# Will this change to a Trainium2 kernel pass its check?

The kernel runs 3 model parts in a row (pe, gru, lumina) on the 8 cores of one Trainium2 chip. It is written with Tile and Bass and kept as a source tree under src/, which a build step joins into one file. The check builds it, runs it in the instruction-level simulator with the race detector on, and compares the outputs with a reference. The source before the change passes.

## The change

~~~diff
--- a/src/gru/drive.py
+++ b/src/gru/drive.py
@@ -1,6 +1,6 @@
 from src.gru import config as c
 R, Z, N = 0, 1, 2
-BLOCK, BANKS = 384, (0, 1, 2, 3, 4, 7)
+BLOCK, BANKS = 384, (0, 1, 2, 5, 7, 3)
 def rows(g):
     return slice(32 * g, 32 * g + 32)
 def selectors(nc, t, k, s):
@@ -13,9 +13,8 @@
     if b == 0:
         for ticket in tk["w_in"]:
             stream.need(pe, ticket)
-    if b in (3, 4):
+    if b == 5:
         s.hm.wait(pe, 1)
-        s.hl.wait(pe, 2)
     at = BLOCK * b
     out = a.bank(BANKS[b], BLOCK, rows=slice(0, 96))
     for q in range(c.K):
--- a/src/gru/load.py
+++ b/src/gru/load.py
@@ -13,18 +13,18 @@
     k["w_back"] = chunked(ins["gru_w_back"], t["w_back"], stream, sp)
     k["gw_o"] = chunked(ins["gru_w_o"], t["gw_o"], stream, sp)
     return k
+def first(nc, t, ins, stream):
+    sp = nc.sync
+    return {"gh0": [stream.load(sp, t["gh0"][32 * g : 32 * g + 16, :], ins["gru_h0"][:, c.W * g : c.W * g + c.W]) for g in range(c.FOLD)],
+            "gb": [stream.load(sp, t["gdrz"][96:97, :], ins["gru_b_in"][0:1536].partition_broadcast(1)),
+                   stream.load(sp, t["gdn"][96:97, :], ins["gru_b_in"][1536:2304].partition_broadcast(1))]}
 def small(nc, t, ins, stream):
     sp = nc.sync
-    k = {"gh0": [stream.load(sp, t["gh0"][32 * g : 32 * g + 16, :], ins["gru_h0"][:, c.W * g : c.W * g + c.W]) for g in range(c.FOLD)]}
-    k["gb_o"] = [stream.load(sp, t["gb_o"][:, :], ins["gru_b_o"][:].partition_broadcast(64))]
-    k["gb_ol"] = []
+    k = {"gb_o": [stream.load(sp, t["gb_o"][:, :], ins["gru_b_o"][:].partition_broadcast(64))], "gb_ol": []}
     for g in range(4):
         at = c.OUT_W * (g % 2)
         k["gb_ol"].append(stream.load(sp, t["gb_ol"][32 * g : 32 * g + 32, :], ins["gru_b_o"][at : at + c.OUT_W].partition_broadcast(32)))
     return k
 def last_rows(nc, t, stream):
     return [stream.load(nc.sync, t["gxl"][32 * g : 32 * g + 32, :], t["y_g"][64:96, c.OUT_W * (g % 2) : c.OUT_W * (g % 2) + c.OUT_W]) for g in range(4)]
-def bias(nc, t, ins, stream):
-    return {"gb": [stream.load(nc.sync, t["gdrz"][96:97, :], ins["gru_b_in"][0:1536].partition_broadcast(1)),
-                   stream.load(nc.sync, t["gdn"][96:97, :], ins["gru_b_in"][1536:2304].partition_broadcast(1))]}
 
--- a/src/gru/plan.py
+++ b/src/gru/plan.py
@@ -8,7 +8,7 @@
     "gxT": ("D", 38656, (128, 8, 96), BF),
     "gsel": ("D", 40192, (97, 6, 32), BF),
     "gdrz": ("D", 55296, (97, 1536), BF),
-    "gdn": ("D", 19456, (97, 768), BF),
+    "gdn": ("D", 25600, (97, 768), BF),
     "gh": ("D", 40960, (128, 192), F32),
     "gh0": ("D", 41728, (128, 192), BF),
     "gzh": ("D", 42112, (128, 192), BF),
--- a/src/gru/section.py
+++ b/src/gru/section.py
@@ -13,11 +13,12 @@
     done = {}
     a.used.clear()
     with tc.tile_critical(name="gru", done=done):
-        tk |= load.bias(nc, t, ins, stream)
         tk["gxl"] = load.last_rows(nc, t, stream)
         e = iter(range(mlp.M))
+        for b in range(3):
+            drive.all_rows(nc, a, t, s, stream, tk, b)
         drive.first_state(nc, a, t, k, s, stream, tk)
-        for b in range(6):
+        for b in range(3, 6):
             drive.all_rows(nc, a, t, s, stream, tk, b)
         down_e(nc, a, t, s, e, 5)
         for gate in (0, 2, 1):
--- a/src/pe/mlp_section.py
+++ b/src/pe/mlp_section.py
@@ -10,13 +10,14 @@
     done = {}
     a.used.clear()
     with tc.tile_critical(name="pe_mlp", done=done):
+        row = stream.load(nc.sync, t["modrow"][:, :], every.rearrange("r o (c p) -> (r o c) p", p=128))
         s.gm.wait(nc.sync, 1)
-        tk |= gru_load.small(nc, t, ins, stream)
-        row = stream.load(nc.sync, t["modrow"][:, :], every.rearrange("r o (c p) -> (r o c) p", p=128))
+        tk |= gru_load.first(nc, t, ins, stream)
         s.up.wait(nc.sync, mlp.M // 2)
         tk |= gru_load.w_in(nc, t, ins, stream)
         s.up.wait(nc.sync, mlp.M)
         tk |= gru_load.weights(nc, t, ins, stream)
+        tk |= gru_load.small(nc, t, ins, stream)
         for m in range(mlp.M):
             mlp.up(nc, a, t, s, stream, tk, m)
             if m == 24:
--- a/src/schedule.py
+++ b/src/schedule.py
@@ -34,19 +34,21 @@
         tk = front.section(tc, a, t, k, ins, stream)
         tc.no_sync_barrier()
         load.own_rows(nc, t, ins)
+        pid = nc.sync.partition_id()
         attention_true_max.again(tc, a, t, k)
-        return tk
-    tk = exchange.scatter(tc, [(t["recv"][:, :, :], t["send"][:, :, :])], body=before_mix)
+        return tk, (pid, nc.scalar.partition_id())
+    tk, (pid, pid_act) = exchange.scatter(tc, [(t["recv"][:, :, :], t["send"][:, :, :])], body=before_mix)
     back.section(tc, a, t, k, ins, stream, tk)
     every = mod.gather(tc, t)
     mlp_section.section(tc, a, t, k, ins, stream, tk, every)
     tc.no_sync_barrier()
-    pid, pid_act = nc.sync.partition_id(), nc.scalar.partition_id()
     y0, y1 = pe_out.buffers(nc), gru_out.buffer(nc)
     to_first(tc, pe_out.sends_g(t, y0[0]), [y0[0][:, :]], "y0")
     tc.no_sync_barrier()
-    exchange.gather(tc, t["hn_all"][:, :, :, :], t["hn_own"][:, :, :], "R p q i -> S p R q i", hold=True,
-                    body=lambda: gru_section.section(tc, a, t, k, ins, stream, tk, every))
+    def before_norm():
+        tc.no_sync_barrier()
+        gru_section.section(tc, a, t, k, ins, stream, tk, every)
+    exchange.gather(tc, t["hn_all"][:, :, :, :], t["hn_own"][:, :, :], "R p q i -> S p R q i", hold=True, body=before_norm)
     tc.no_sync_barrier()
     to_first(tc, pe_out.sends_e(t, y0[1]) + gru_out.sends(t, y1), [y0[1][:, :], y1[:, :]], "y1")
     flag = l_true_max.load_flag(nc, t)
~~~

## Review

The change moves gdn, changes the list of PSUM banks, drops a wait on s.hl and moves loads. Which files make up the source tree, so that the placement, semaphore and queue definitions can be found?

~~~text
$ wc -l src/*
     1 src/NAME
   206 src/build.py
    50 src/common/arena.py
    15 src/common/attend.py
    51 src/common/consts.py
    22 src/common/exchange.py
    18 src/common/first.py
    17 src/common/norm.py
     4 src/common/order.py
    13 src/common/rope.py
    45 src/common/sems.py
    23 src/common/stream.py
    15 src/common/turns.py
     4 src/common/warm.py
     4 src/gru/config.py
    52 src/gru/drive.py
    29 src/gru/load.py
    49 src/gru/out.py
    27 src/gru/plan.py
    79 src/gru/recur.py
    93 src/gru/section.py
    40 src/lumina/attention.py
    34 src/lumina/attention_true_max.py
    26 src/lumina/bound.py
     6 src/lumina/config.py
    37 src/lumina/fold.py
    41 src/lumina/ln.py
    44 src/lumina/load.py
    49 src/lumina/mlp.py
    41 src/lumina/mod.py
     9 src/lumina/out.py
    72 src/lumina/plan.py
    28 src/lumina/proj.py
    68 src/lumina/qkv.py
    90 src/lumina/sections.py
    20 src/lumina/tables.py
     8 src/main.py
    94 src/pe/attention.py
    50 src/pe/attention_true_max.py
    49 src/pe/back.py
     9 src/pe/config.py
   119 src/pe/front.py
    62 src/pe/ln_a.py
    94 src/pe/ln_m.py
    42 src/pe/load.py
    63 src/pe/mlp.py
    47 src/pe/mlp_section.py
    13 src/pe/out.py
    65 src/pe/plan.py
    37 src/pe/proj.py
   122 src/pe/qkv.py
    64 src/schedule.py
  2360 total
~~~

The list shows src/gru/drive.py with 52 lines and src/gru/plan.py with 27 among the files. What does src/gru/drive.py wait for in each block of all_rows, and which banks and tiles do first_state and all_rows touch?

~~~text
$ cat -n src/gru/drive.py | sed -n '1,52p'
1	from src.gru import config as c
2	R, Z, N = 0, 1, 2
3	BLOCK, BANKS = 384, (0, 1, 2, 3, 4, 7)
4	def rows(g):
5	    return slice(32 * g, 32 * g + 32)
6	def selectors(nc, t, k, s):
7	    s.se.up(nc.vector.memset(t["gsel"][:, :, :], 0.0))
8	    s.se.wait(nc.vector, 1)
9	    nc.vector.memset(t["gsel"][96:97, :, :], 1.0)
10	    s.se.up(nc.vector.tensor_copy(t["gsel"][0:96, :, 0:16], k.ident[0:96, 0:96].rearrange("p (t i) -> p t i", t=c.STEPS)))
11	def all_rows(nc, a, t, s, stream, tk, b):
12	    pe = nc.tensor
13	    if b == 0:
14	        for ticket in tk["w_in"]:
15	            stream.need(pe, ticket)
16	    if b in (3, 4):
17	        s.hm.wait(pe, 1)
18	        s.hl.wait(pe, 2)
19	    at = BLOCK * b
20	    out = a.bank(BANKS[b], BLOCK, rows=slice(0, 96))
21	    for q in range(c.K):
22	        last = pe.matmul(out, lhsT=t["gxT"][:, q, :], rhs=t["w_in"][:, q, at : at + BLOCK], start=q == 0, stop=q == c.K - 1)
23	    s.pb.up(last)
24	def driven(t, at, w):
25	    return t["gdrz"][:, at : at + w] if at < 1536 else t["gdn"][:, at - 1536 : at - 1536 + w]
26	def store_all(nc, a, t, s, b):
27	    src, out = a.bank(BANKS[b], BLOCK, rows=slice(0, 96)), driven(t, BLOCK * b, BLOCK)[0:96]
28	    if b % 2:
29	        s.pb.wait(nc.scalar, b + 1)
30	        s.da.up(nc.scalar.copy(out, src))
31	    else:
32	        s.pb.wait(nc.vector, b + 1)
33	        s.dv.up(nc.vector.tensor_copy(out, src))
34	def share(nc, a, t, s, stream, tk, step, gate):
35	    pe = nc.tensor
36	    for ticket in tk["gb"]:
37	        stream.need(pe, ticket)
38	    (s.r, s.z, s.t2)[gate].wait(pe, step)
39	    s.dv.wait(pe, gate + 1)
40	    s.da.wait(pe, gate + 1)
41	    for g in range(c.FOLD):
42	        pe.matmul(a.bank(gate, c.W, rows(g)), lhsT=t["gsel"][:, step, :], rhs=driven(t, c.D * gate + c.W * g, c.W), start=True, stop=gate == 2, skip_group_check=True)
43	def first_state(nc, a, t, k, s, stream, tk):
44	    for ticket in tk["gh0"]:
45	        stream.need(nc.tensor, ticket)
46	    s.h.wait(nc.tensor, 1)
47	    s.pt.up(turn(nc, a, t["gh0"], k, True, True))
48	def turn(nc, a, part, k, start, stop):
49	    nc.tensor.matmul(a.bank(3, 128), lhsT=part[:, 0:128], rhs=k.ident, start=start, stop=stop, skip_group_check=True)
50	    for half in range(2):
51	        last = nc.tensor.matmul(a.bank(4, 128, rows=slice(64 * half, 64 * half + 64)), lhsT=part[:, 128:192], rhs=k.ident, start=start, stop=stop, skip_group_check=True)
52	    return last
~~~

The file list gives src/gru/plan.py as 27 lines, and the change moves gdn there from 19456 to 25600. Which tiles of region D have offsets and sizes that overlap the new gdn range?

~~~text
$ cat -n src/gru/plan.py | sed -n '1,27p'
1	from src.common.arena import BF, F32
2	PLAN = {
3	    "w_in": ("B", 0, (128, 6, 2304), BF),
4	    "w_back": ("B", 27648, (128, 6, 2304), BF),
5	    "gw_o": ("B", 55296, (128, 6, 768), BF),
6	    "gtr": ("D", 27136, (128, 6, 64), BF),
7	    "gb_ol": ("D", 27904, (128, 384), BF),
8	    "gxT": ("D", 38656, (128, 8, 96), BF),
9	    "gsel": ("D", 40192, (97, 6, 32), BF),
10	    "gdrz": ("D", 55296, (97, 1536), BF),
11	    "gdn": ("D", 19456, (97, 768), BF),
12	    "gh": ("D", 40960, (128, 192), F32),
13	    "gh0": ("D", 41728, (128, 192), BF),
14	    "gzh": ("D", 42112, (128, 192), BF),
15	    "gon": ("D", 42496, (128, 192), BF),
16	    "ghT": ("D", 43008, (128, 6, 6, 32), BF),
17	    "gr": ("D", 45312, (128, 192), F32),
18	    "gz": ("D", 46080, (128, 192), F32),
19	    "gt": ("D", 49152, (128, 192), F32),
20	    "gn": ("D", 49920, (128, 192), F32),
21	    "glast": ("D", 50688, (128, 6, 32), BF),
22	    "gb_o": ("D", 51200, (64, 768), BF),
23	    "gom": ("D", 58368, (128, 192), F32),
24	    "gyp": ("D", 61440, (64, 768), BF),
25	    "gxl": ("D", 62976, (128, 384), BF),
26	    "gyl": ("D", 14336, (128, 384), BF),
27	}
~~~

The file list gives src/gru/section.py as 93 lines, and the change reorders the blocks there around first_state. In what order do the engines run in the section?

~~~text
$ cat -n src/gru/section.py | sed -n '1,80p'
1	from src.common.sems import Sems, close
2	from src.common.warm import warm
3	from src.gru import config as c
4	from src.gru import drive, load, out, recur
5	from src.lumina import fold, ln
6	from src.lumina import load as l_load
7	from src.pe import mlp
8	FREES = (5, 11, 17, 19)
9	def section(tc, a, t, k, ins, stream, tk, every):
10	    nc = tc.nc
11	    s = Sems(tc, "g", own="ho fin", pe="pb pt pr pz pn pe pl dn fm ht bt", act="r z n hl da", dve="dv h t1 t2 zh om on hm yp yl fy y st fi fo hr",
12	             pool="kp rs rv rp")
13	    done = {}
14	    a.used.clear()
15	    with tc.tile_critical(name="gru", done=done):
16	        tk |= load.bias(nc, t, ins, stream)
17	        tk["gxl"] = load.last_rows(nc, t, stream)
18	        e = iter(range(mlp.M))
19	        drive.first_state(nc, a, t, k, s, stream, tk)
20	        for b in range(6):
21	            drive.all_rows(nc, a, t, s, stream, tk, b)
22	        down_e(nc, a, t, s, e, 5)
23	        for gate in (0, 2, 1):
24	            drive.share(nc, a, t, s, stream, tk, 0, gate)
25	        for step in range(c.STEPS):
26	            for gate in (0, 2, 1):
27	                recur.state_share(nc, a, t, s, stream, tk, step, gate)
28	            if step + 1 < c.STEPS:
29	                drive.share(nc, a, t, s, stream, tk, step + 1, 0)
30	                down_e(nc, a, t, s, e, 1)
31	                drive.share(nc, a, t, s, stream, tk, step + 1, 2)
32	            else:
33	                out.early(nc, a, t, s, stream, tk)
34	            recur.turn_state(nc, a, t, k, s, step, "zh")
35	            if step + 1 < c.STEPS:
36	                drive.share(nc, a, t, s, stream, tk, step + 1, 1)
37	            recur.turn_state(nc, a, t, k, s, step, "on")
38	            down_e(nc, a, t, s, e, 2 if step + 1 < c.STEPS else 0)
39	        out.last(nc, a, t, s)
40	        s.pb.wait(nc.sync, 6)
41	        tk |= l_load.gate_up(nc, t, ins, stream)
42	        tk["lw_o"] = []
43	        for part in range(3):
44	            s.dn.wait(nc.sync, part + 1)
45	            tk["lw_o"] += l_load.w_o(nc, t, ins, stream, part)
46	        s.dn.wait(nc.sync, 4)
47	        tk |= l_load.rows(nc, t, every, stream)
48	        recur.store_rest(nc, a, t, s, 0)
49	        for b in (1, 3, 5):
50	            drive.store_all(nc, a, t, s, b)
51	        for step in range(c.STEPS):
52	            recur.gates(nc, a, t, s, step)
53	            recur.store_rest(nc, a, t, s, step + 1)
54	        for ticket in tk["gh0"]:
55	            stream.need(nc.vector, ticket)
56	        s.h.up(nc.vector.tensor_copy(t["gh"][:, :], t["gh0"][:, :]))
57	        recur.store_main(nc, a, t, s, 0)
58	        for b in (0, 2, 4):
59	            drive.store_all(nc, a, t, s, b)
60	        for step in range(c.STEPS):
61	            recur.products(nc, a, t, s, step)
62	            recur.store_main(nc, a, t, s, step + 1)
63	        out.add_last(nc, a, t, s)
64	        s.yl.wait(nc.vector, 1)
65	        ln.stats(nc, t, s, t["gyl"][:, :])
66	        out.add_early(nc, a, t, s)
67	        down_e(nc, a, t, s, e, 5)
68	        ln.mix(nc, a, t, k, s, 2)
69	        ln.unmix(nc, a, t, s, 2)
70	        for n in range(1, 6):
71	            recur.keep(nc, t, s, n)
72	        out.residuals(nc, t, s, stream, tk)
73	        ln.rstd(nc, t, k, s)
74	        ln.normalize_first(nc, t, s)
75	        down_e(nc, a, t, s, e, 5)
76	        ln.transpose(nc, a, t, k, s, t["lh1"], 2, 3)
77	        ln.store(nc, a, t, s, t["hn_own"][:, :, :], 2, 3)
78	        down_e(nc, a, t, s, e, mlp.M)
79	        s.z.wait(nc.tensor, c.STEPS)
80	        s.dn.up(mlp.spread_e(nc, a, t, stream, tk))
~~~

The three reads show gdn now spanning 25600 to 27136 (768 x 2 bytes), with gtr beginning at 27136, block 5 in bank 3 where turn writes, and blocks 3 and 4 in banks 5 and 7 with no wait. The hazards are banks 5 and 7 against other writers or readers, bank 3 against store_main, and the missing hl wait. Which banks do the lines of src/gru/recur.py touch?

~~~text
$ cat -n src/gru/recur.py | sed -n '1,79p'
1	from concourse import mybir
2	from src.gru import config as c
3	from src.gru.drive import N, R, Z, rows, turn
4	AF = mybir.ActivationFunctionType
5	ALU = mybir.AluOpType
6	def state_share(nc, a, t, s, stream, tk, step, gate):
7	    pe = nc.tensor
8	    if step == 0 and gate == 0:
9	        for ticket in tk["w_back"]:
10	            stream.need(pe, ticket)
11	    if gate == 0:
12	        s.hm.wait(pe, step + 1)
13	        s.hl.wait(pe, 2 * step + 2)
14	    at = c.D * gate
15	    for q in range(c.K):
16	        for g in range(c.FOLD):
17	            out = a.bank(gate, c.W, rows(g), at=c.W if gate == 2 else 0)
18	            last = pe.matmul(out, lhsT=t["ghT"][:, step, q, :], rhs=t["w_back"][:, q, at + c.W * g : at + c.W * g + c.W],
19	                             start=gate == 2 and q == 0, stop=q == c.K - 1, skip_group_check=True)
20	    (s.pr, s.pz, s.pn)[gate].up(last)
21	def gates(nc, a, t, s, step):
22	    s.pr.wait(nc.scalar, step + 1)
23	    s.t1.wait(nc.scalar, step)
24	    s.r.up(nc.scalar.activation(t["gr"][:, :], a.bank(R, c.W), AF.Sigmoid))
25	    s.pz.wait(nc.scalar, step + 1)
26	    s.om.wait(nc.scalar, step)
27	    s.z.up(nc.scalar.activation(t["gz"][:, :], a.bank(Z, c.W), AF.Sigmoid))
28	    s.t2.wait(nc.scalar, step + 1)
29	    s.on.wait(nc.scalar, step)
30	    s.n.up(nc.scalar.activation(t["gn"][:, :], t["gt"][:, :], AF.Tanh))
31	def products(nc, a, t, s, step):
32	    v = nc.vector
33	    s.r.wait(v, step + 1)
34	    s.pn.wait(v, step + 1)
35	    s.n.wait(v, step)
36	    s.t1.up(v.tensor_tensor(out=t["gt"][:, :], in0=a.bank(N, c.W, at=c.W), in1=t["gr"][:, :], op=ALU.mult))
37	    s.t1.wait(v, step + 1)
38	    s.t2.up(v.tensor_tensor(out=t["gt"][:, :], in0=a.bank(N, c.W), in1=t["gt"][:, :], op=ALU.add))
39	    s.z.wait(v, step + 1)
40	    s.h.wait(v, step + 1)
41	    s.pt.wait(v, step + 1)
42	    s.zh.up(v.tensor_tensor(out=t["gzh"][:, :], in0=t["gz"][:, :], in1=t["gh"][:, :], op=ALU.mult))
43	    s.om.up(v.tensor_scalar(t["gom"][:, :], t["gz"][:, :], -1.0, 1.0, ALU.mult, ALU.add))
44	    s.n.wait(v, step + 1)
45	    s.om.wait(v, step + 1)
46	    s.on.up(v.tensor_tensor(out=t["gon"][:, :], in0=t["gom"][:, :], in1=t["gn"][:, :], op=ALU.mult))
47	def turn_state(nc, a, t, k, s, step, which):
48	    if which == "zh":
49	        s.zh.wait(nc.tensor, step + 1)
50	        turn(nc, a, t["gzh"], k, True, False)
51	    else:
52	        s.on.wait(nc.tensor, step + 1)
53	        s.pt.up(turn(nc, a, t["gon"], k, False, True))
54	def cut(x):
55	    return x.rearrange("p (g i) -> p g i", g=c.FOLD)
56	def store_main(nc, a, t, s, n):
57	    s.pt.wait(nc.vector, n + 1)
58	    if n < c.STEPS:
59	        s.hm.up(nc.vector.tensor_copy(t["ghT"][:, n, 0:4, :], cut(a.bank(3, 128))))
60	        if n:
61	            s.on.wait(nc.vector, n)
62	            s.h.up(nc.vector.tensor_tensor(out=t["gh"][:, :], in0=t["gzh"][:, :], in1=t["gon"][:, :], op=ALU.add))
63	    else:
64	        s.hm.up(nc.vector.tensor_copy(t["glast"][:, 0:4, 16:32], cut(a.bank(3, 128))[:, :, 0:16]))
65	def store_rest(nc, a, t, s, n):
66	    s.pt.wait(nc.scalar, n + 1)
67	    for half in range(2):
68	        p = slice(64 * half, 64 * half + 64)
69	        src = cut(a.bank(4, 128, rows=p))[:, half::2, :]
70	        if n < c.STEPS:
71	            s.hl.up(nc.scalar.copy(t["ghT"][p, n, 4:6, :], src))
72	        else:
73	            s.hl.up(nc.scalar.copy(t["glast"][p, 4:6, 16:32], src[:, :, 0:16]))
74	def keep(nc, t, s, n):
75	    s.hm.wait(nc.gpsimd, n + 1)
76	    s.hl.wait(nc.gpsimd, 2 * n + 2)
77	    src = t["ghT"][:, n, :, 0:16]
78	    out = t["gtr"][:, :, 16 * n - 16 : 16 * n] if n < 5 else t["glast"][:, :, 0:16]
79	    s.kp.up(nc.gpsimd.tensor_copy(out, src))
~~~

The file list gives src/pe/mlp.py as 63 lines and src/gru/section.py imports it for mlp.M and spread_e. Which banks and tiles do its functions use, in particular banks 5 and 7, and what does it wait for?

~~~text
$ cat -n src/pe/mlp.py | sed -n '1,63p'
1	from concourse import mybir
2	from src.pe import config as c
3	AF = mybir.ActivationFunctionType
4	ALU = mybir.AluOpType
5	M = c.HIDDEN // 128
6	UP_BANKS = (0, 1, 4, 5)
7	CHUNKS = (6, 7, 0, 1, 2, 3, 4, 5)
8	def up(nc, a, t, s, stream, tk, m):
9	    pe = nc.tensor
10	    half, at = m // 16, 128 * (m % 16)
11	    if m % 16 == 0:
12	        for ticket in tk["w_up", half]:
13	            stream.need(pe, ticket)
14	    s.ge.wait(pe, m - 3)
15	    ps = a.bank(UP_BANKS[m % 4], 160)
16	    for ch in range(c.K):
17	        last = pe.matmul(ps, lhsT=t[f"w_up{half}"][:, ch, at : at + 128], rhs=t["h2T"][:, ch, :], start=ch == 0, stop=ch == c.K - 1)
18	    s.up.up(last)
19	def gelu(nc, a, t, s, m):
20	    s.up.wait(nc.scalar, m + 1)
21	    s.ge.up(nc.scalar.activation(t["hid"][:, m, :], a.bank(UP_BANKS[m % 4], 160), AF.Gelu_apprx_tanh, bias=t["vec"][:, 16 + m : 17 + m]))
22	def down_g(nc, a, t, s, stream, tk, i):
23	    ch = CHUNKS[i]
24	    s.yt.wait(nc.tensor, i - 1)
25	    out = g_part(a, i)
26	    for m in range(M):
27	        s.ge.wait(nc.tensor, m + 1)
28	        stream.need(nc.tensor, tk["w_down"][m // 4])
29	        last = nc.tensor.matmul(out, lhsT=t["w_down"][:, m, 128 * ch : 128 * ch + 128], rhs=t["hid"][:, m, 0:96], start=m == 0, stop=m == M - 1, skip_group_check=True)
30	    s.dn.up(last)
31	def g_part(a, i):
32	    return a.bank(2 + i % 2, 96, at=96 * (i // 2))
33	def finish_g(nc, a, t, s, i):
34	    ch = CHUNKS[i]
35	    s.dn.wait(nc.vector, i + 1)
36	    s.xm.wait(nc.vector, 2)
37	    s.yt.up(nc.vector.scalar_tensor_tensor(t["gxT"][:, ch, :], g_part(a, i), t["vec"][:, 48 + ch : 49 + ch], t["xT"][:, ch, :], ALU.mult, ALU.add))
38	def turn_back(nc, a, t, k, s, which):
39	    s.ge.wait(nc.tensor, M)
40	    for i in which:
41	        ch = CHUNKS[i]
42	        s.yt.wait(nc.tensor, i + 1)
43	        last = nc.tensor.transpose(a.bank_bf(4, 128, rows=slice(0, 96), at=128 * ch), t["gxT"][:, ch, :], k.ident)
44	    s.yr.up(last)
45	def store_rows(nc, a, t, s):
46	    s.yr.wait(nc.scalar, s.yr.count())
47	    s.y.up(nc.scalar.copy(t["y_g"][:, :], a.bank_bf(4, 1024, rows=slice(0, 96))))
48	def down_e(nc, a, t, i):
49	    for n in range(2):
50	        last = nc.tensor.matmul(a.bank(6, rows=slice(64 * n, 64 * n + 64)), lhsT=t["hid"][:, i, 96:160], rhs=t["w_down"][:, i, 512 * n : 512 * n + 512], start=i == 0, stop=False, skip_group_check=True)
51	    return last
52	def spread_e(nc, a, t, stream, tk):
53	    for ticket in (tk["row"]["ls_m"], tk["row"]["b_down"]):
54	        stream.need(nc.tensor, ticket)
55	    for x, bank in (("b_down", 6), ("ls_m", 1)):
56	        for n in range(2):
57	            last = nc.tensor.matmul(a.bank(bank, rows=slice(64 * n, 64 * n + 64)), lhsT=t["ones"][0:1, 0:64], rhs=t[x][:, 512 * n : 512 * n + 512], start=bank == 1, stop=True, skip_group_check=True)
58	    return last
59	def finish_e(nc, a, t, s):
60	    v = nc.vector
61	    s.fy.wait(v, s.fy.up(v.tensor_copy(t["tmp_e"][:, :], a.bank(1))))
62	    s.fy.wait(v, s.fy.up(v.tensor_tensor(out=t["tmp_e"][:, :], in0=a.bank(6), in1=t["tmp_e"][:, :], op=ALU.mult)))
63	    s.y.up(v.tensor_tensor(out=t["y_e"][:, :], in0=t["xb_e"][:, :], in1=t["tmp_e"][:, :], op=ALU.add))
~~~

The change reorders loads in src/pe/mlp_section.py, placing the modrow load ahead of the gm wait and gru_load.first behind it. What stands in the whole section, and which tiles does it use?

~~~text
$ cat -n src/pe/mlp_section.py | sed -n '1,47p'
1	from src.common.sems import Sems, close
2	from src.gru import drive
3	from src.gru import load as gru_load
4	from src.lumina import bound, fold, mod, tables
5	from src.lumina import load as l_load
6	from src.pe import ln_m, mlp
7	def section(tc, a, t, k, ins, stream, tk, every):
8	    nc = tc.nc
9	    s = Sems(tc, "pm", own="ge yt y fin", pe="mt gt lt lp up dn yr", pool="ld", dve="mc lf lw lc se gm xm lq ls lb lf2")
10	    done = {}
11	    a.used.clear()
12	    with tc.tile_critical(name="pe_mlp", done=done):
13	        s.gm.wait(nc.sync, 1)
14	        tk |= gru_load.small(nc, t, ins, stream)
15	        row = stream.load(nc.sync, t["modrow"][:, :], every.rearrange("r o (c p) -> (r o c) p", p=128))
16	        s.up.wait(nc.sync, mlp.M // 2)
17	        tk |= gru_load.w_in(nc, t, ins, stream)
18	        s.up.wait(nc.sync, mlp.M)
19	        tk |= gru_load.weights(nc, t, ins, stream)
20	        for m in range(mlp.M):
21	            mlp.up(nc, a, t, s, stream, tk, m)
22	            if m == 24:
23	                tables.transpose(nc, a, t, k, s)
24	        s.ge.wait(nc.tensor, mlp.M - 3)
25	        fold.head_vectors(nc, a, t, k, s, stream, tk)
26	        bound.spread(nc, a, t, s)
27	        mod.columns(nc, a, t, k, s, stream, row)
28	        s.lc.wait(nc.tensor, 1)
29	        for i in range(8):
30	            mlp.down_g(nc, a, t, s, stream, tk, i)
31	        mlp.turn_back(nc, a, t, k, s, range(8))
32	        for m in range(mlp.M):
33	            mlp.gelu(nc, a, t, s, m)
34	        mlp.store_rows(nc, a, t, s)
35	        tables.duplicate(nc, t, s, stream, tk)
36	        s.gm.up(nc.vector.memset(t["gh0"][:, :], 0.0))
37	        ln_m.residual(nc, a, t, s)
38	        bound.squares(nc, t, s, stream, tk)
39	        tables.store(nc, a, t, s)
40	        mod.store_columns(nc, a, t, s)
41	        fold.store_gains(nc, a, t, s)
42	        bound.store(nc, a, t, s)
43	        drive.selectors(nc, t, k, s)
44	        for i in range(8):
45	            fold.projections(nc, t, s, stream, tk, range(2 * i, 2 * i + 2))
46	            mlp.finish_g(nc, a, t, s, i)
47	        close(nc, a, s, done, "dve act pe pool", [(s.ge, ["hid"]), (s.yt, ["gxT"]), (s.y, ["y_g", 2])], [every])
~~~

The change moves the gru bias loads into gru_load.first and gdn to 25600, so lifetimes of the tiles of region D decide much. Which tiles of src/pe/plan.py lie in region D across 25600 to 27136, 55296 to 58368 and 41728 to 42112?

~~~text
$ cat -n src/pe/plan.py | sed -n '1,65p'
1	from src.common.arena import BF, F32, I32
2	PLAN = {
3	    "x": ("A", 0, (128, 10, 1024), BF),
4	    "hT": ("A", 20480, (128, 8, 1280), BF),
5	    "wraw": ("A", 40960, (128, 3, 8, 128), BF),
6	    "wqkv": ("A", 47104, (128, 3, 8, 128), BF),
7	    "hrow0": ("A", 53248, (128, 1024), BF),
8	    "hrow1": ("A", 55296, (128, 1024), BF),
9	    "hrow2": ("D", 30720, (128, 1024), BF),
10	    "qk0": ("A", 57344, (128, 2, 1280), BF),
11	    "csrow": ("A", 62464, (128, 2, 10, 32), BF),
12	    "w_down": ("A", 0, (128, 32, 1024), BF),
13	    "w_up0": ("B", 0, (128, 8, 2048), BF),
14	    "w_up1": ("B", 32768, (128, 8, 2048), BF),
15	    "w_o": ("C", 0, (128, 8, 1024), BF),
16	    "vec": ("D", 3136, (128, 64), F32),
17	    "lbd": ("D", 3776, (128, 8), F32),
18	    "gain": ("D", 3328, (128, 8), F32),
19	    "gb_a": ("D", 3424, (128, 2, 8), BF),
20	    "mv": ("D", 3456, (128, 16, 2), F32),
21	    "rs": ("D", 3584, (128, 16), F32),
22	    "beff": ("D", 3648, (128, 4), F32),
23	    "raw": ("D", 3680, (128, 2, 12), F32),
24	    "ksm": ("D", 3360, (128, 16), F32),
25	    "fm": ("D", 3808, (128, 8), F32),
26	    "flag": ("D", 3840, (1, 1), I32),
27	    "fmx": ("D", 2912, (128, 2, 3), F32),
28	    "cosT": ("D", 4096, (128, 1280), BF),
29	    "sinT": ("D", 6656, (128, 1280), BF),
30	    "Q": ("D", 9216, (128, 1280), BF),
31	    "K": ("D", 11776, (128, 1280), BF),
32	    "csdup": ("D", 19456, (128, 2, 10, 128), BF),
33	    "V": ("D", 14336, (128, 10, 192), BF),
34	    "bvrow": ("D", 18176, (128, 128), BF),
35	    "braw": ("D", 28672, (1, 3, 128), BF),
36	    "sq0": ("D", 25600, (128, 512), BF),
37	    "sq1": ("D", 26624, (128, 512), BF),
38	    "rope_tmp": ("D", 32768, (128, 2, 512), BF),
39	    "PT": ("D", 19456, (128, 3, 1024), BF),
40	    "nmx": ("D", 27648, (128, 10, 2), BF),
41	    "nmT": ("D", 28160, (128, 256), BF),
42	    "rc": ("D", 30720, (128, 2, 256), F32),
43	    "cl": ("D", 61440, (128, 2, 256), F32),
44	    "send": ("D", 34816, (128, 8, 160), BF),
45	    "recv": ("D", 37376, (128, 8, 160), BF),
46	    "xo_g": ("D", 39936, (96, 1024), BF),
47	    "xo_e": ("D", 41984, (128, 512), BF),
48	    "ls_a": ("D", 43008, (128, 1024), BF),
49	    "b_down": ("D", 46848, (1, 1024), BF),
50	    "b_o": ("D", 49152, (1, 1024), BF),
51	    "ls_m": ("D", 53248, (1, 1024), BF),
52	    "xb_g": ("D", 55296, (96, 1024), F32),
53	    "xb_e": ("D", 59392, (128, 512), F32),
54	    "h2T": ("D", 61440, (128, 8, 160), BF),
55	    "ones": ("D", 64000, (128, 128), BF),
56	    "vrow": ("D", 64256, (64, 128), BF),
57	    "hid": ("D", 4096, (128, 32, 160), BF),
58	    "lb_o": ("D", 19456, (1, 1024), BF),
59	    "xT": ("D", 19456, (128, 8, 96), F32),
60	    "tmp_e": ("D", 16640, (128, 512), F32),
61	    "h2_g": ("D", 25600, (96, 1024), BF),
62	    "h2_e": ("D", 27648, (128, 512), BF),
63	    "y_g": ("D", 28672, (96, 1024), BF),
64	    "y_e": ("D", 30720, (128, 512), BF),
65	}
~~~

The tiles of src/lumina may share region D with the gru tiles as well, since src/gru/section.py loads l_load tiles from line 41 on. Which tiles of src/lumina/plan.py overlap 25600 to 27136 in region D?

~~~text
$ cat -n src/lumina/plan.py | sed -n '1,72p'
1	from src.common.arena import BF, F32, I32
2	EARLY = {
3	    "w_mod": ("A", 0, (128, 12, 1152), BF),
4	    "modv": ("D", 14336, (65, 384), F32),
5	    "bmod": ("D", 64512, (65, 384), BF),
6	    "lvrow": ("D", 18688, (12, 128), BF),
7	    "condb": ("D", 18944, (128, 12), BF),
8	    "lwraw": ("C", 0, (128, 12, 576), BF),
9	    "lgrow": ("C", 13824, (3, 128), BF),
10	    "lcs": ("C", 14080, (128, 2, 2, 32), BF),
11	    "lcsdup": ("C", 14336, (128, 2, 2, 128), BF),
12	    "modrow": ("C", 15360, (72, 128), F32),
13	    "cosL": ("C", 15872, (128, 256), BF),
14	    "sinL": ("D", 18944, (128, 256), BF),
15	    "modT": ("D", 15104, (128, 72), F32),
16	    "scaleT": ("D", 15392, (128, 72), F32),
17	    "modb": ("D", 15680, (128, 72), BF),
18	    "lbias": ("D", 3904, (128, 16), F32),
19	    "lgv": ("D", 3968, (128, 4), F32),
20	    "lraw": ("D", 4000, (128, 12), F32),
21	    "lmv": ("D", 4064, (128, 4), F32),
22	    "lbv": ("D", 64512, (1, 192), BF),
23	    "lgp": ("D", 64256, (1, 128), BF),
24	    "lgs": ("D", 3008, (1, 4), BF),
25	    "lsb": ("D", 2944, (128, 4), F32),
26	    "lflag": ("D", 2976, (1, 1), I32),
27	    "lwqkv": ("D", 31744, (128, 6, 576), BF),
28	}
29	PLAN = {
30	    "lw_oa": ("A", 0, (128, 8, 1536), BF),
31	    "lw_ob": ("A", 24576, (128, 4, 1536), BF),
32	    "lw_gate": ("B", 0, (128, 12, 512), BF),
33	    "lw_up": ("B", 12288, (128, 12, 512), BF),
34	    "lw_down": ("A", 36864, (128, 4, 1536), BF),
35	    "mod2": ("D", 4096, (128, 384), F32),
36	    "mod3": ("D", 5632, (128, 384), F32),
37	    "mod4": ("D", 7168, (128, 384), F32),
38	    "mod5": ("D", 8704, (128, 384), F32),
39	    "lt32": ("D", 10240, (128, 384), F32),
40	    "lxm": ("D", 11776, (128, 384), F32),
41	    "lh1": ("D", 15872, (128, 384), BF),
42	    "hn_own": ("A", 36864, (128, 6, 32), BF),
43	    "hn_all": ("D", 22528, (128, 8, 6, 32), BF),
44	    "hn2": ("A", 37248, (128, 6, 256), BF),
45	    "lqg": ("A", 40320, (128, 3, 256), BF),
46	    "lsq": ("A", 41856, (128, 3, 256), BF),
47	    "lq0": ("A", 43392, (128, 3, 256), BF),
48	    "lrs": ("A", 44928, (128, 3, 256), BF),
49	    "ltmp": ("A", 46464, (128, 3, 256), BF),
50	    "lrope": ("A", 48000, (128, 3, 256), BF),
51	    "lk2": ("A", 49536, (64, 256), BF),
52	    "lV": ("A", 50048, (128, 2, 320), BF),
53	    "lP": ("A", 51328, (128, 3, 2, 256), BF),
54	    "lln": ("B", 59392, (128, 768), F32),
55	    "lnmx": ("A", 54400, (128, 4), BF),
56	    "lnmT": ("A", 54432, (128, 256), BF),
57	    "lrc": ("A", 54944, (128, 3, 256), F32),
58	    "lsend": ("A", 58016, (128, 8, 2, 32), BF),
59	    "lrecv": ("A", 59040, (128, 8, 2, 32), BF),
60	    "lrb": ("A", 60064, (128, 4, 32), BF),
61	    "lmodh": ("B", 27648, (128, 384), F32),
62	    "lh2": ("B", 29184, (128, 384), BF),
63	    "lh2_own": ("B", 29952, (128, 12, 32), BF),
64	    "lh2_all": ("B", 30720, (128, 8, 12, 32), BF),
65	    "lsg": ("B", 36864, (128, 4, 256), F32),
66	    "lhid": ("B", 40960, (128, 4, 256), BF),
67	    "lps0": ("B", 43008, (128, 1536), BF),
68	    "lps1": ("B", 46080, (128, 1536), BF),
69	    "lpr": ("B", 49152, (128, 2, 1536), BF),
70	    "lout": ("B", 55296, (128, 2, 1536), BF),
71	    "ly": ("B", 64512, (128, 384), BF),
72	}
~~~

The reads gave the placements: gdn row 96 lies at 25600 to 27136, beside h2_g (96 rows) and over the bytes of sq0 and of the first half of sq1 (128 rows), and modrow sits at C 15360 inside w_o (C 0 to 16384). Row 96 of those tiles, modrow without gm, and banks 3, 5 and 7 stay open. src/pe/mlp_section.py runs straight after back.section and mod.gather in src/schedule.py, and modrow would now load without the gm wait. Which tiles does src/pe/back.py use at its end, and what does its close name?

~~~text
$ cat -n src/pe/back.py | sed -n '1,49p'
1	from src.common.sems import Sems, close
2	from src.common.warm import warm
3	from src.lumina import load as l_load
4	from src.lumina import mod
5	from src.pe import ln_m, load, proj
6	def section(tc, a, t, k, ins, stream, tk):
7	    nc = tc.nc
8	    s = Sems(tc, "pb", own="h2 mv fin", pe="vt mb pj fm tr xr", act="vec xc", dve="pp st ag fi fo hr", pool="ve rs")
9	    done = {}
10	    a.used.clear()
11	    with tc.tile_critical(name="pe_back", done=done):
12	        mod.product(nc, a, t, s, stream, tk, range(12))
13	        mod.bias(nc, a, t, s, stream, tk)
14	        ln_m.vectors(nc, a, t, k, s, stream, tk)
15	        proj.seed(nc, a, t, k, s)
16	        proj.project(nc, a, t, s, "e")
17	        proj.project(nc, a, t, s, "g", 0)
18	        ln_m.fold_mix(nc, a, t, k, s)
19	        proj.project(nc, a, t, s, "g", 1)
20	        ln_m.turn_residual(nc, a, t, k, s, 0)
21	        ln_m.transpose(nc, a, t, k, s, "e")
22	        ln_m.turn_residual(nc, a, t, k, s, 1)
23	        ln_m.transpose(nc, a, t, k, s, "g")
24	        warm(nc, a, t, 4, 0)
25	        ln_m.store_vectors(nc, a, t, s)
26	        mod.store(nc, a, t, s)
27	        proj.keep(nc, a, t, s, "e")
28	        for n in range(2):
29	            proj.keep(nc, a, t, s, "g", n)
30	        for own in "eg":
31	            ln_m.store(nc, a, t, s, nc.scalar, own)
32	        proj.prepare(nc, t, s, stream, tk)
33	        ln_m.stats(nc, a, t, s, "e")
34	        ln_m.aggregate(nc, t, s, "e")
35	        ln_m.stats(nc, a, t, s, "g", 0)
36	        ln_m.fold_out(nc, a, t, s)
37	        ln_m.normalize(nc, t, s, "e")
38	        ln_m.stats(nc, a, t, s, "g", 1)
39	        ln_m.aggregate(nc, t, s, "g")
40	        ln_m.store(nc, a, t, s, nc.vector, "e")
41	        ln_m.normalize(nc, t, s, "g")
42	        ln_m.store(nc, a, t, s, nc.vector, "g")
43	        for own in "eg":
44	            ln_m.rstd(nc, t, k, s, own)
45	        s.pj.wait(nc.sync, 1)
46	        tk["w_down"] = load.down(nc, t, ins, stream, 0) + tk["w_down"]
47	        s.pj.wait(nc.sync, 3)
48	        tk |= l_load.projections(nc, t, ins, stream)
49	        close(nc, a, s, done, "dve act pe pool", [(s.mv, ["modv", 3])], most=s.h2)
~~~

src/pe/plan.py puts sq0 and sq1 over 25600 to 27648 and h2_g over 25600 to 27648, and gdn now lies at 25600 to 27136, inside that range. Which lines of src use h2_g, sq0, sq1, gdn, gdrz, xb_g, h2_e, w_o, modrow, gh0, gb_ol or gb_o?

~~~text
$ grep -rnE '"(h2_g|gdn|gdrz|xb_g|h2_e|w_o|modrow|gh0|gb_ol|gb_o)"|"sq|h2_|xb_' src
src/pe/proj.py:9:    stream.need(nc.vector, tk["w_o"][ch // 4])
src/pe/proj.py:10:    s.wo.up(nc.vector.tensor_tensor(out=t["w_o"][:, ch, :], in0=t["w_o"][:, ch, :], in1=t["ls_a"][:, :], op=ALU.mult))
src/pe/proj.py:29:            last = nc.tensor.matmul(place(a, own, n), lhsT=t["recv"][:, ch, 0 : c.G], rhs=t["w_o"][:, ch, 512 * n : 512 * n + 512], start=False, stop=ch == 7, skip_group_check=True)
src/pe/proj.py:32:                last = nc.tensor.matmul(a.bank(2, rows=slice(64 * f, 64 * f + 64)), lhsT=t["recv"][:, ch, c.G :], rhs=t["w_o"][:, ch, 512 * f : 512 * f + 512], start=False, stop=ch == 7, skip_group_check=True)
src/pe/proj.py:37:    s.xc.up(nc.scalar.copy(t["xb_" + own][:, 512 * n : 512 * n + 512], place(a, own, n)))
src/pe/mlp.py:63:    s.y.up(v.tensor_tensor(out=t["y_e"][:, :], in0=t["xb_e"][:, :], in1=t["tmp_e"][:, :], op=ALU.add))
src/pe/plan.py:15:    "w_o": ("C", 0, (128, 8, 1024), BF),
src/pe/plan.py:36:    "sq0": ("D", 25600, (128, 512), BF),
src/pe/plan.py:37:    "sq1": ("D", 26624, (128, 512), BF),
src/pe/plan.py:52:    "xb_g": ("D", 55296, (96, 1024), F32),
src/pe/plan.py:53:    "xb_e": ("D", 59392, (128, 512), F32),
src/pe/plan.py:61:    "h2_g": ("D", 25600, (96, 1024), BF),
src/pe/plan.py:62:    "h2_e": ("D", 27648, (128, 512), BF),
src/pe/ln_m.py:49:    s.hr.up(norm.normalize(nc, t["h2_" + own][:, :], t["xb_" + own][:, :], mv(t, own)[:, 0:1], rs(t, own)))
src/pe/ln_m.py:51:    h = t["h2_" + own]
src/pe/ln_m.py:85:        x = t["xb_g"][:, 512 * half + 128 * ch : 512 * half + 128 * ch + 128]
src/pe/mlp_section.py:15:        row = stream.load(nc.sync, t["modrow"][:, :], every.rearrange("r o (c p) -> (r o c) p", p=128))
src/pe/mlp_section.py:36:        s.gm.up(nc.vector.memset(t["gh0"][:, :], 0.0))
src/pe/load.py:34:    k["w_o"] = [stream.load(nc.sync, t["w_o"][:, 4 * m : 4 * m + 4, :], w_o[:, 4 * m : 4 * m + 4, :]) for m in range(2)]
src/pe/qkv.py:84:    s.sq.up(nc.vector.tensor_tensor(out=t[f"sq{m % 2}"][:, 0:n], in0=q, in1=q, op=ALU.mult))
src/pe/qkv.py:88:    s.nr.up(nc.tensor.matmul(a.bank(BANK[m], n), lhsT=k.head_mean, rhs=t[f"sq{m % 2}"][:, 0:n], start=True, stop=True, skip_group_check=True))
src/gru/drive.py:25:    return t["gdrz"][:, at : at + w] if at < 1536 else t["gdn"][:, at - 1536 : at - 1536 + w]
src/gru/drive.py:44:    for ticket in tk["gh0"]:
src/gru/drive.py:47:    s.pt.up(turn(nc, a, t["gh0"], k, True, True))
src/gru/section.py:54:        for ticket in tk["gh0"]:
src/gru/section.py:56:        s.h.up(nc.vector.tensor_copy(t["gh"][:, :], t["gh0"][:, :]))
src/gru/plan.py:7:    "gb_ol": ("D", 27904, (128, 384), BF),
src/gru/plan.py:10:    "gdrz": ("D", 55296, (97, 1536), BF),
src/gru/plan.py:11:    "gdn": ("D", 19456, (97, 768), BF),
src/gru/plan.py:13:    "gh0": ("D", 41728, (128, 192), BF),
src/gru/plan.py:22:    "gb_o": ("D", 51200, (64, 768), BF),
src/gru/load.py:18:    k = {"gh0": [stream.load(sp, t["gh0"][32 * g : 32 * g + 16, :], ins["gru_h0"][:, c.W * g : c.W * g + c.W]) for g in range(c.FOLD)]}
src/gru/load.py:19:    k["gb_o"] = [stream.load(sp, t["gb_o"][:, :], ins["gru_b_o"][:].partition_broadcast(64))]
src/gru/load.py:20:    k["gb_ol"] = []
src/gru/load.py:23:        k["gb_ol"].append(stream.load(sp, t["gb_ol"][32 * g : 32 * g + 32, :], ins["gru_b_o"][at : at + c.OUT_W].partition_broadcast(32)))
src/gru/load.py:28:    return {"gb": [stream.load(nc.sync, t["gdrz"][96:97, :], ins["gru_b_in"][0:1536].partition_broadcast(1)),
src/gru/load.py:29:                   stream.load(nc.sync, t["gdn"][96:97, :], ins["gru_b_in"][1536:2304].partition_broadcast(1))]}
src/gru/out.py:26:    for ticket in tk["gb_o"] + tk["gb_ol"] + tk["gxl"]:
src/gru/out.py:29:    s.rs.up(pool.tensor_tensor(out=t["gyp"][:, :], in0=t["y_g"][0:64, 0:768], in1=t["gb_o"][:, :], op=ALU.add))
src/gru/out.py:31:    s.rs.up(pool.tensor_tensor(out=t["gxl"][:, :], in0=t["gxl"][:, :], in1=t["gb_ol"][:, :], op=ALU.add))
(48 lines in all)
~~~

The reads show sq0 and sq1 used only at src/pe/qkv.py lines 84 and 88 among the printed lines. Blocks 3 and 4 now use banks 5 and 7, which the pe_mlp section may use too. Which lines in src/pe name a bank, and who reads banks 5 and 7 in the pe_mlp section?

~~~text
$ grep -rnE 'bank(_bf)?\(|BANKS?\b.*= \(|BANK\b.*= ' src/pe
src/pe/proj.py:6:    return a.bank(n, rows=slice(0, 96)) if own == "g" else a.bank(2)
src/pe/proj.py:25:                pe.matmul(a.bank(2, rows=slice(64 * f, 64 * f + 64)), lhsT=t["ones"][0:1, 0:64], rhs=t["lb_o"][:, 512 * f : 512 * f + 512], start=False, stop=False, skip_group_check=True)
src/pe/proj.py:32:                last = nc.tensor.matmul(a.bank(2, rows=slice(64 * f, 64 * f + 64)), lhsT=t["recv"][:, ch, c.G :], rhs=t["w_o"][:, ch, 512 * f : 512 * f + 512], start=False, stop=ch == 7, skip_group_check=True)
src/pe/mlp.py:6:UP_BANKS = (0, 1, 4, 5)
src/pe/mlp.py:15:    ps = a.bank(UP_BANKS[m % 4], 160)
src/pe/mlp.py:21:    s.ge.up(nc.scalar.activation(t["hid"][:, m, :], a.bank(UP_BANKS[m % 4], 160), AF.Gelu_apprx_tanh, bias=t["vec"][:, 16 + m : 17 + m]))
src/pe/mlp.py:32:    return a.bank(2 + i % 2, 96, at=96 * (i // 2))
src/pe/mlp.py:43:        last = nc.tensor.transpose(a.bank_bf(4, 128, rows=slice(0, 96), at=128 * ch), t["gxT"][:, ch, :], k.ident)
src/pe/mlp.py:47:    s.y.up(nc.scalar.copy(t["y_g"][:, :], a.bank_bf(4, 1024, rows=slice(0, 96))))
src/pe/mlp.py:50:        last = nc.tensor.matmul(a.bank(6, rows=slice(64 * n, 64 * n + 64)), lhsT=t["hid"][:, i, 96:160], rhs=t["w_down"][:, i, 512 * n : 512 * n + 512], start=i == 0, stop=False, skip_group_check=True)
src/pe/mlp.py:57:            last = nc.tensor.matmul(a.bank(bank, rows=slice(64 * n, 64 * n + 64)), lhsT=t["ones"][0:1, 0:64], rhs=t[x][:, 512 * n : 512 * n + 512], start=bank == 1, stop=True, skip_group_check=True)
src/pe/mlp.py:61:    s.fy.wait(v, s.fy.up(v.tensor_copy(t["tmp_e"][:, :], a.bank(1))))
src/pe/mlp.py:62:    s.fy.wait(v, s.fy.up(v.tensor_tensor(out=t["tmp_e"][:, :], in0=a.bank(6), in1=t["tmp_e"][:, :], op=ALU.mult)))
src/pe/attention_true_max.py:20:                ps = a.bank(h, w)
src/pe/attention_true_max.py:26:            ps = a.bank_bf(4 + h, 128, rows=row)
src/pe/attention_true_max.py:37:                nc.tensor.matmul(a.bank(pair + h, Q, at=Q * kt), lhsT=t["K"][head(h), 128 * j : 128 * j + 128], rhs=t["Q"][head(h), q], start=True, stop=False)
src/pe/attention_true_max.py:38:                nc.tensor.matmul(a.bank(pair + h, Q, at=Q * kt), lhsT=t["ones"][row, :], rhs=t["nmT"][row, :], start=False, stop=True)
src/pe/attention_true_max.py:40:        nc.scalar.activation(p, a.bank(pair, 1024), AF.Exp, scale=c.SCALE)
src/pe/attention_true_max.py:44:                nc.tensor.matmul(a.bank(bank, Q, at=Q * h), lhsT=t["V"][:, j, 64 * h : 64 * h + 128], rhs=p[:, 512 * h + Q * kt : 512 * h + Q * kt + Q],
src/pe/attention_true_max.py:48:        nc.vector.reciprocal(rc, a.bank(bank, Q, rows=head(1 - h), at=Q * h))
src/pe/attention_true_max.py:50:        attend.weigh(nc, out, cut(a.bank(bank, Q, rows=head(h), at=Q * h)), cut(rc))
src/pe/ln_m.py:12:    s.vt.up(nc.tensor.transpose(a.bank_bf(3, 64, at=64), t["vrow"][:, :], k.ident[0:64, 0:64]))
src/pe/ln_m.py:15:    s.vec.up(nc.scalar.copy(t["vec"][:, :], a.bank_bf(3, 64, at=64)))
src/pe/ln_m.py:34:    s.fm.up(norm.fold_mix(nc, a.bank(3, 2), k.mix2, mv(t, "e")))
src/pe/ln_m.py:37:    s.fo.up(nc.vector.tensor_copy(mv(t, "e"), a.bank(3, 2)))
src/pe/ln_m.py:55:            ps = a.bank_bf(4 + ch // 5, 96, at=128 * (ch % 5))
src/pe/ln_m.py:62:            last = nc.tensor.transpose(a.bank_bf(3 - j // 2, 128, at=128 * (j % 2)), h[:, 128 * j : 128 * j + 128], k.ident)
src/pe/ln_m.py:77:            scale(nc, t, s, eng, ch, t["h2T"][:, ch, 0:96], a.bank_bf(4 + ch // 5, 96, at=128 * (ch % 5)))
src/pe/ln_m.py:81:                scale(nc, t, s, eng, 4 * f + j, t["h2T"][:, 4 * f + j, 96:160], a.bank_bf(3 - j // 2, 64, at=128 * (j % 2) + 64 * f))
src/pe/ln_m.py:86:        last = nc.tensor.transpose(a.bank(6 + half, 96, at=96 * ch), x, k.ident32[0:96, 0:96])
src/pe/ln_m.py:94:        s.xm.up(v.tensor_tensor(out=t["xT"][:, cut, :], in0=a.bank(6 + half, 384).rearrange("p (c r) -> p c r", c=4), in1=shift, op=ALU.add))
src/pe/ln_a.py:16:            pe.matmul(a.bank(6, 1, at=m), lhsT=t["wraw"][:, m, ch, :], rhs=b_a[:, ch : ch + 1], start=ch == 0, stop=False)
src/pe/ln_a.py:17:        pe.matmul(a.bank(6, 1, at=m), lhsT=t["braw"][:, m, :], rhs=one, start=False, stop=True)
src/pe/ln_a.py:18:    row = a.bank(6, 128, rows=slice(0, 1), at=64)
src/pe/ln_a.py:25:    nc.scalar.copy(t["beff"][:, 0:2], a.bank(6, 2))
src/pe/ln_a.py:26:    s.be.up(nc.scalar.copy(t["bvrow"][0:1, :], a.bank(6, 128, rows=slice(0, 1), at=64)))
src/pe/ln_a.py:55:    ps, h = a.bank_bf(i % 2), t[f"hrow{i % 3}"]
src/pe/ln_a.py:61:    ps = a.bank_bf(i % 2).rearrange("p (c r) -> p c r", c=c.K)
src/pe/attention.py:29:            last = nc.tensor.matmul(a.bank(pair_of(n) + h, Q, at=Q * kt), lhsT=t["K"][head(h), 128 * j : 128 * j + 128], rhs=t["Q"][head(h), q], start=True, stop=True, skip_group_check=True)
src/pe/attention.py:36:    s.ex.up(nc.scalar.activation(t["PT"][:, n % 3, :], a.bank(pair_of(n), 1024), AF.Exp, bias=t["ksm"][:, BIAS + u : BIAS + u + 1], scale=c.SCALE))
(58 lines in all)
~~~

The register lifetime and the unprinted bank lines stay open, with low weight. Does the check confirm that the changed kernel passes?

## Verdict

1. The change gives blocks 3, 4, 5 banks 5, 7, 3, runs blocks 0 to 2 before first_state, loads the gru bias rows and modrow earlier, moves gdn, moves partition_id and adds a barrier.
2. Bank 3: turn writes it, store_main reads it, and hm 1 still holds block 5 back. Bank 4 is no longer a block's bank; recur.py line 13 waits for hl before the next turn.
3. Banks 5 and 7: gelu reads bank 5 ahead of store_rows on the scalar engine; ln_m.residual reads bank 7, and turn_back waits for the last finish_g. share waits for dv 3 and da 3 before the steps.
4. Blocks 0 to 2 wait for no store, so no cycle appears.
5. gdn ends at 25600 + 97-row width 1536 = 27136, where gtr begins; hn_all ends at 22528 + 3072 = 25600. h2_g and xb_g use rows 0 to 95, the bias row is 96. The printed uses of sq0 and sq1 are in qkv.py. share needs the gb tickets.
6. modrow lies in w_o's bytes, but sync waited for pj 3 in back.py.
7. Open with low weight: register lifetime of pid, unprinted bank lines. The heaviest risk, bank reuse, likely comes out ordered.

Forecast: passes.

## The check

~~~text
tile_stack_pe_gru_lumina.py: 50 modules, 2208 lines
Relative error of output 0 in the simulator: 3.136e-03
Relative error of output 1 in the simulator: 4.564e-03
Relative error of output 2 in the simulator: 5.013e-03
1 passed
~~~

## What the pass rests on

The check passed, with output errors of 3.136e-03, 4.564e-03 and 5.013e-03, so the answer holds, though a pass does not show which order carries it. The new bank list puts block 5 into bank 3, where first_state leaves data for store_main, and drive.py keeps a wait on hm for that block. Does the check fail when that wait alone is removed?

In src/gru/drive.py the wait for hm 1 in block 5 guards bank 3. first_state writes the transposed state there on the PE, and store_main of src/gru/recur.py reads it on the vector engine and then increments hm. Without the wait the PE runs blocks 3, 4 and 5 behind first_state with nothing that answers to the vector engine's read, so block 5's first matmul into bank 3 is unordered with that read. The failure should be a data race between the PE write and the vector copy.

~~~diff
--- a/src/gru/drive.py
+++ b/src/gru/drive.py
@@ -13,8 +13,6 @@
     if b == 0:
         for ticket in tk["w_in"]:
             stream.need(pe, ticket)
-    if b == 5:
-        s.hm.wait(pe, 1)
     at = BLOCK * b
     out = a.bank(BANKS[b], BLOCK, rows=slice(0, 96))
     for q in range(c.K):
~~~

The build should succeed, and the race detector should stop the run with a RaceCondition on the PSUM pair banks23, between block 5's PE matmul into bank 3 and the vector copy of store_main that reads bank 3 into ghT.

~~~text
tile_stack_pe_gru_lumina.py: 50 modules, 2206 lines
E   concourse.bass_interp.WorkerRaceCondition: Worker process crashed during simulation: 1 (exit code 1), 2 (exit code 1), 3 (exit code 1), 4 (exit code 1), 5 (exit code 1), 6 (exit code 1), 7 (exit code 1), 8 (exit code 1)
E   Worker 1 raised bass_rust.PsumBankConflict: PSUM bank conflict (core 0): PE WRITE(banks23) and the earlier DVE READ(banks23) both use PSUM bank 3, partitions 0-31, and nothing orders them: the earlier instruction is DVE instruction #219 and engine PE is only synchronized with DVE instructions through #218. Two engines may not access one 2048-byte PSUM bank within the same 32-partition quadrant at the same time, reads included and whether or not their bytes overlap (here partitions 0-127 on DVE and 0-95 on PE): the bank is one single-ported RAM per partition and the hardware does not arbitrate. On trn2 the NEFF runs to completion and NRT reports TRAINIUM_NC_ERROR_TYPE_PSUM_COLLISION (NRT_EXEC_COMPLETED_WITH_ERR, code 1004), a colliding read can return corrupted data and a colliding Activation or DVE write is mostly dropped; measured for every pairing of a PE write, an Activation read or write and a DVE read or write in one block, clean across quadrants and across banks. Order the two with a semaphore wait, or put them on different banks. (neuron-cc's scheduler fences such pairs, i
E   Prior Instruction I-4073 : DVE TensorCopy wait:S[pe_1]>=13 out=[dt.bfloat16@timed_kernel/ghT_206_set:[[1152, 128], [1, 128]]] in=[dt.float32@banks23_set+512:[[1024, 128], [1, 128]]]  update:S[dve_7]++1 layer=timed_kernel
E   Current Instruction I-3258 :  PE Matmult out=[dt.float32@banks23_set+512:[[1024, 96], [1, 384]]] in=[dt.bfloat16@timed_kernel/w_in_193_set+1920:[[13824, 128], [1, 384]], dt.bfloat16@timed_kernel/gxT_198_set:[[768, 128], [1, 96]]] start_tensor_calc=True stop_tensor_calc=False tile_size=(128, 128) tile_position=(0, 0)  layer=timed_kernel
E   Prior READ AP: PhysicalAccessPattern(ap=[[1024, 128], [1, 128]], offset=512, dtype=dt.float32, dynamic_ap_info=None, memref='banks23', memsetref='banks23_set', shape_register=None, bass_ap=None)
E   Current WRITE AP: PhysicalAccessPattern(ap=[[1024, 96], [1, 384]], offset=512, dtype=dt.float32, dynamic_ap_info=None, memref='banks23', memsetref='banks23_set', shape_register=None, bass_ap=None)
E   Prior Instruction Traceback:
E     File "test_sim_stack_pe_gru_lumina.py", line 1161, in test_tile_stack_pe_gru_lumina
E       _rtest()
E     File "test_sim_stack_pe_gru_lumina.py", line 867, in test_tile_stack_pe_gru_lumina
E       _ret = tile_stack_pe_gru_lumina_kernel(tc, ins, outs)
E     File "src/main.py:8, in tile_stack_pe_gru_lumina_kernel
E       schedule__run(tc, ins, outs)
E     File "src/schedule.py:51, in schedule__run
E       common_exchange__gather(tc, t["hn_all"][:, :, :, :], t["hn_own"][:, :, :], "R p q i -> S p R q i", hold=True, body=before_norm)
E     File "src/common/exchange.py:13, in common_exchange__gather
E       body()
E     File "src/schedule.py:50, in before_norm
E       gru_section__section(tc, a, t, k, ins, stream, tk, every)
E     File "src/gru/section.py:58, in gru_section__section
E       gru_recur__store_main(nc, a, t, s, 0)
E     File "src/gru/recur.py:59, in gru_recur__store_main
E       s.hm.up(nc.vector.tensor_copy(t["ghT"][:, n, 0:4, :], gru_recur__cut(a.bank(3, 128))))
E   Current Instruction Traceback:
E     File "test_sim_stack_pe_gru_lumina.py", line 1161, in test_tile_stack_pe_gru_lumina
E       _rtest()
E     File "test_sim_stack_pe_gru_lumina.py", line 867, in test_tile_stack_pe_gru_lumina
E       _ret = tile_stack_pe_gru_lumina_kernel(tc, ins, outs)
E     File "src/main.py:8, in tile_stack_pe_gru_lumina_kernel
E       schedule__run(tc, ins, outs)
E     File "src/schedule.py:51, in schedule__run
E       common_exchange__gather(tc, t["hn_all"][:, :, :, :], t["hn_own"][:, :, :], "R p q i -> S p R q i", hold=True, body=before_norm)
E     File "src/common/exchange.py:13, in common_exchange__gather
E       body()
E     File "src/schedule.py:50, in before_norm
E       gru_section__section(tc, a, t, k, ins, stream, tk, every)
E     File "src/gru/section.py:22, in gru_section__section
E       gru_drive__all_rows(nc, a, t, s, stream, tk, b)
E     File "src/gru/drive.py:19, in gru_drive__all_rows
E       last = pe.matmul(out, lhsT=t["gxT"][:, q, :], rhs=t["w_in"][:, q, at : at + gru_drive__BLOCK], start=q == 0, stop=q == gru_config__K - 1)
E   (The other workers' errors are in this exception's `raised`, and on stderr.)
1 failed
~~~

## Why

In src/gru/drive.py, first_state makes the PE write bank 3 through turn, and store_main in src/gru/recur.py copies from that bank to ghT on the vector engine and increments hm. Block 5 now takes bank 3, and its wait for hm 1 orders its matmuls behind that copy. The changed kernel passed; with this wait alone removed, the run stopped with a PsumBankConflict between block 5's matmul and that copy, the PE being synchronized with DVE only through #218 while the copy is #219. The runs do not isolate what keeps banks 5 and 7, the moved gdn, the moved loads, partition_id or the added barrier safe.

To carry away: with the PE's wait for hm 1 ahead of the block that reuses bank 3, both source versions passed, and without it the changed kernel failed.

Read before the verdict: src/gru/drive.py:1-52, src/gru/plan.py:1-27, src/gru/section.py:1-80, src/gru/recur.py:1-79, src/pe/mlp.py:1-63, src/pe/mlp_section.py:1-47, src/pe/plan.py:1-65, src/lumina/plan.py:1-72, src/pe/back.py:1-49.
